# Will this change to a Trainium2 kernel pass its check?

The kernel runs 3 model parts in a row (amd135, samvit, qwen05) on the 8 cores of one Trainium2 chip. It is written with Tile and Bass and kept as a source tree under src/, which a build step joins into one file. The check builds it, runs it in the instruction-level simulator with the race detector on, and compares the outputs with a reference. The source before the change passes.

## The change

~~~diff
--- a/src/amd135/attend.py
+++ b/src/amd135/attend.py
@@ -33,5 +33,5 @@
     softmax.mixed(k, 3 * r + 2, 2, 12 * r + 12)
     for g in range(GROUPS):
         for w in range(WINDOWS):
-            softmax.weights(k, 12 * r + 4 * g + w, columns.width(w))
+            softmax.weights(k, 12 * r + 4 * g + w, 128 - 32 * w, 32 if w == 1 else 0)
 
--- a/src/amd135/columns.py
+++ b/src/amd135/columns.py
@@ -2,7 +2,7 @@
 from src.common import softmax
 from src.common.pe import add
 HALVES = (slice(0, 64), slice(64, 128))
-PARTS = {0: [(0, 128)], 1: [(32, 64), (64, 128)], 2: [(64, 128)], 3: [(96, 128)]}
+FIRST = (0, 0, 64, 96)
 def scores(k, r, g, w):
     t, s, pe = k.t, k.s, k.pe
     m, n = 12 * r + 4 * g + w, 128 - 32 * w
@@ -27,7 +27,8 @@
     last.then_inc(s.st, 1)
 def values(k, r, g, w):
     t, s, pe = k.t, k.s, k.pe
-    m, n = 12 * r + 4 * g + w, 128 - 32 * w
+    m, lo = 12 * r + 4 * g + w, FIRST[w]
+    n = 128 - lo
     pe.wait_ge(s.ex, m + 1)
     if w == 0:
         pe.wait_ge(s.va, r + 1)
@@ -39,13 +40,9 @@
             hl = 2 * hd + a
             v0 = 65 * (4 * g + hl)
             for u in range(2):
-                for lo, hi in PARTS[w]:
-                    at = hd * 2 * n + u * n + lo - 32 * w
-                    lhsT = t.pT[:, m % 3, a, at : at + hi - lo]
-                    first = w == 0 and hl == 0 and u == 0
-                    out = t.bank(3)[lo:hi, 65 * hl : 65 * hl + 65]
-                    last = add(pe, out, lhsT, t.vg[:, 2 * w + u, v0 : v0 + 65], start=first, stop=w == 3 and hl == 3 and u == 1)
+                at = (2 * hd + u) * n
+                out = t.bank(3)[lo:128, 65 * hl : 65 * hl + 65]
+                first, end = w == 0 and hl == 0 and u == 0, w == 3 and hl == 3 and u == 1
+                last = add(pe, out, t.pT[:, m % 4, a, at : at + n], t.vg[:, 2 * w + u, v0 : v0 + 65], start=first, stop=end)
     last.then_inc(s.pvd, 1)
-def width(w):
-    return 4 * (128 - 32 * w)
 
--- a/src/common/arena.py
+++ b/src/common/arena.py
@@ -32,12 +32,12 @@
     ("mE", [2, 6], BF, None),
     ("mL", [6], BF, None),
     ("mT", [3, P], BF, None),
-    ("pT", [3, 2, 512], BF, None),
+    ("pT", [4, 2, 512], BF, None),
     ("rs4", [3, 4], F32, None),
     ("mix", [768], BF, None),
     ("mixT", [6, P], BF, None),
-    ("sg", [2, 512], BF, None),
-    ("hid", [2, 768], BF, None),
+    ("sg", [2, 512], BF, "@pT"),
+    ("hid", [2, 768], BF, "@pT+4096"),
     ("hidT", [24, P], BF, None),
     ("stat", [16], F32, None),
     ("lnst", [16], F32, None),
@@ -78,13 +78,14 @@
     ("yb", [7, 16], BF, "@pT+3904"),
     ("yo", [896], BF, "@pT+4160"),
     ("tabA", [384], F32, "@hidT"),
-    ("tabT", [640], F32, "@ra"),
     ("tabB", [512], F32, "@hidT+1536"),
     ("tq", [1], F32, "@hidT+3584"),
     ("vrow", [P], BF, "@hidT+3648"),
     ("cs2", [2, 32], BF, "@hidT+3904"),
     ("knock", [16], BF, "@hidT+4096"),
     ("knocks", [8, 16], BF, "@hidT+4160"),
+    ("tabT", [640], F32, "@ring+110592"),
+    ("vrow2", [P], BF, "@ring+113152"),
 ]
 BANKS = 8
 class Arena:
--- a/src/common/consts.py
+++ b/src/common/consts.py
@@ -2,11 +2,9 @@
 from concourse import bass
 from src.common.kinds import ALU, BF, CORES, F32, NEG, P
 VECS = [
-    ("amd135_g_a", 0, 0, 6), ("amd135_g_m", 0, 6, 6), ("amd135_g_a", 1, 12, 6), ("amd135_g_m", 1, 18, 6),
-    ("samvit_g_a", None, 24, 6), ("samvit_b_a", None, 30, 6), ("samvit_g_m", None, 36, 6), ("samvit_b_m", None, 42, 6),
-    ("samvit_b_q", None, 48, 6), ("samvit_b_k", None, 54, 6),
-    ("qwen05_g_a", None, 60, 7), ("qwen05_g_m", None, 67, 7), ("qwen05_b_q", None, 74, 7),
-    ("qwen05_b_k", None, 81, 1), ("qwen05_b_v", None, 82, 1),
+    ("samvit_g_a", 24, 6), ("samvit_b_a", 30, 6), ("samvit_g_m", 36, 6), ("samvit_b_m", 42, 6), ("samvit_b_q", 48, 6),
+    ("samvit_b_k", 54, 6), ("qwen05_g_a", 60, 7), ("qwen05_g_m", 67, 7), ("qwen05_b_q", 74, 7), ("qwen05_b_k", 81, 1),
+    ("qwen05_b_v", 82, 1),
 ]
 COS, NVEC = 83, 85
 BROWS = [("samvit_b_v", 0, 1), ("samvit_b_o", 1, 1), ("samvit_b_up", 2, 4), ("samvit_b_down", 6, 1)]
@@ -28,53 +26,66 @@
     return a, b, c, d
 def load(k):
     nc, t, ins = k.nc, k.t, k.ins
-    a, b, c, d = tables(nc)
-    me = nc.sync.partition_id()
+    a, b, c, k.tab_turn = tables(nc)
     x = ins["amd135_x"][:, :].rearrange("(j r i) f -> r j i f", r=CORES, i=16)
-    nc.sync.dma_start(t.xb[:], x[me])
-    me2 = nc.scalar.partition_id()
+    nc.sync.dma_start(t.xb[:], x[nc.sync.partition_id()])
     nc.scalar.dma_start(t.tabA[:], a[:, :])
+    for i, name in enumerate(("amd135_g_a", "amd135_g_m")):
+        nc.scalar.dma_start(t.vrow[12 * i : 12 * i + 12, :], ins[name][:, :].rearrange("l (n p) -> (l n) p", p=P))
+    me = nc.scalar.partition_id()
     for j, name in enumerate(("amd135_cos", "amd135_sin")):
         turn = ins[name][:, :].rearrange("(j r i) f -> r j i f", r=CORES, i=16)
-        nc.scalar.dma_start(t.cs2[:, j], turn[me2])
-    for name, layer, col, n in VECS:
-        src = ins[name][:] if layer is None else ins[name][layer]
-        nc.gpsimd.dma_start(t.vrow[col : col + n, :], src.rearrange("(n p) -> n p", p=P))
-    for i, name in enumerate(("qwen05_cos", "qwen05_sin")):
-        src = bass.AP(tensor=ins[name][:, :].tensor, offset=0, ap=[[32, 1], [0, 4], [1, 32]])
-        nc.gpsimd.dma_start(t.vrow[COS + i : COS + i + 1, :].rearrange("p (n e) -> p n e", n=4), src)
-    nc.scalar.dma_start(t.tabT[:], d[:, :])
+        nc.scalar.dma_start(t.cs2[:, j], turn[me])
+    nc.scalar.dma_start(t.tq[:], c[me])
     nc.scalar.dma_start(t.tabB[:], b[:, :].broadcast_to([P, 512]))
-    nc.scalar.dma_start(t.tq[:], c[me2])
-    nc.gpsimd.memset(t.brow[:], 0.0)
-    for name, row, n in BROWS:
-        nc.gpsimd.dma_start(t.brow[row : row + n, :], ins[name][:].rearrange("(n f) -> n f", f=768))
-    parity = nc.sync.partition_id() % 2
-    bias = ins["samvit_pos_bias"][:, :]
-    for a_half in range(2):
-        src = bass.AP(tensor=bias.tensor, offset=2047 * a_half + 896 - 128 * parity, ap=[[1, P], [4094, 6], [1, 256]])
-        nc.sync.dma_start(t.hank[:, a_half], src)
 def build(k):
     nc, t = k.nc, k.t
     v = nc.vector
+    v.tensor_copy(t.eye[:], t.tabA[:].rearrange("p (n f) -> p n f", n=3))
+    nc.tensor.transpose(t.bank16(7)[:, 0:24], t.vrow[0:24, :], t.eye[0:24, 0, 0:24])
     v.tensor_copy(t.x[:], t.xb[:])
-    v.tensor_copy(t.eye[:], t.tabA[:].rearrange("p (n f) -> p n f", n=3))
+    v.tensor_copy(t.vecs[:, 0:24], t.bank16(7)[:, 0:24])
     v.tensor_copy(t.cs[:, 0:2], t.cs2[:])
     v.tensor_scalar(t.cs[:, 2:4], t.cs2[:], 0.125, None, ALU.mult)
     v.tensor_scalar(t.mask[:], t.tabB[:].rearrange("p (r i) -> p r i", r=8), t.tq[:], NEG, ALU.is_gt, ALU.mult)
     v.tensor_copy(t.maskw[:].rearrange("p u (r i) -> p u r i", r=8), t.mask[:, :, 0:32].rearrange("p r (u i) -> p u r i", u=2))
+    nc.gpsimd.memset(t.stat[:, 15:16], -0.5)
+    nc.gpsimd.memset(t.vA[:], 1.0)
+    nc.gpsimd.memset(t.mT[:], 0.0)
+    nc.gpsimd.memset(t.pT[:, 1], 0.0)
+    nc.gpsimd.memset(t.ones[:], 1.0)
+    nc.gpsimd.memset(t.ones32[:], 1.0)
+    nc.gpsimd.memset(t.brow[:], 0.0)
+def load_later(k):
+    t, s, ins, sp = k.t, k.s, k.ins, k.sp
+    for name, col, n in VECS:
+        sp.dma_start(t.vrow2[col - 24 : col - 24 + n, :], ins[name][:].rearrange("(n p) -> n p", p=P)).then_inc(s.lc, 16)
+    for i, name in enumerate(("qwen05_cos", "qwen05_sin")):
+        src = bass.AP(tensor=ins[name][:, :].tensor, offset=0, ap=[[32, 1], [0, 4], [1, 32]])
+        dst = t.vrow2[COS - 24 + i : COS - 23 + i, :].rearrange("p (n e) -> p n e", n=4)
+        sp.dma_start(dst, src).then_inc(s.lc, 16)
+    sp.dma_start(t.tabT[:], k.tab_turn[:, :]).then_inc(s.lc, 16)
+    for name, row, n in BROWS:
+        sp.dma_start(t.brow[row : row + n, :], ins[name][:].rearrange("(n f) -> n f", f=768)).then_inc(s.lb, 16)
+    parity = sp.partition_id() % 2
+    bias = ins["samvit_pos_bias"][:, :]
+    for a in range(2):
+        src = bass.AP(tensor=bias.tensor, offset=2047 * a + 896 - 128 * parity, ap=[[1, P], [4094, 6], [1, 256]])
+        sp.dma_start(t.hank[:, a], src).then_inc(s.lb, 16)
+def build_later(k):
+    t, s, v = k.t, k.s, k.dve
+    k.pe.wait_ge(s.lc, 16 * (len(VECS) + 3))
+    columns = t.bank16(7)[:, 0 : NVEC - 24]
+    k.pe.wait_ge(s.qt, 1)
+    k.pe.transpose(columns, t.vrow2[0 : NVEC - 24, :], t.eye[0 : NVEC - 24, 0, 0 : NVEC - 24]).then_inc(s.lv2, 1)
+    v.wait_ge(s.lv2, 1)
+    v.tensor_copy(t.vecs[:, 24:NVEC], columns).then_inc(s.lv2, 1)
     v.tensor_copy(t.turn[:], t.tabT[:].rearrange("p (n f) -> p n f", n=5))
     own = t.eye[:, 1, 0:2].unsqueeze(1).broadcast_to([P, 7, 2])
     v.tensor_scalar(t.mnew[:].rearrange("p (g b) -> p g b", b=2), own, -NEG, NEG, ALU.mult, ALU.add)
-    nc.gpsimd.memset(t.ones[:], 1.0)
-    nc.gpsimd.memset(t.ones32[:], 1.0)
-    nc.gpsimd.memset(t.vA[:], 1.0)
-    nc.gpsimd.memset(t.mT[:], 0.0)
-    nc.gpsimd.memset(t.stat[:, 15:16], -0.5)
-    columns = t.bank16(7)[:, 0:NVEC]
-    nc.tensor.transpose(columns, t.vrow[0:NVEC, :], t.eye[0:NVEC, 0, 0:NVEC])
-    v.tensor_copy(t.vecs[:, 0:NVEC], columns)
-    v.tensor_scalar(t.vecs[:, 48:54], t.vecs[:, 48:54], 0.125, None, ALU.mult)
+    v.wait_ge(s.lv2, 2)
+    v.tensor_scalar(t.vecs[:, 48:54], t.vecs[:, 48:54], 0.125, None, ALU.mult).then_inc(s.lv2, 1)
+    k.pe.wait_ge(s.lv2, 2)
 def gain(k, col):
     return lambda c0, c1: k.t.vecs[:, col + c0 : col + c1].unsqueeze(2).broadcast_to([P, c1 - c0, P])
 
--- a/src/common/signals.py
+++ b/src/common/signals.py
@@ -6,6 +6,7 @@
 gu sg hid th hT2 dn
 xa lxa y0a ly0 y1a ly1
 pk lpk pv lpv bn
+lc lb lv2
 kn ck cka ckv hq lhq
 qp qa qd qg pga pgb lpg y2a ly2
 ea ev ep eg es
--- a/src/common/softmax.py
+++ b/src/common/softmax.py
@@ -1,6 +1,7 @@
 from src.common.kinds import ACT, ALU, P, X
 from src.common.pe import add
 RING = 3
+KEPT = 4
 def open_unit(k, n):
     if n >= RING:
         k.pe.wait_ge(k.s.mxf, n - RING + 1)
@@ -13,13 +14,14 @@
     half = slice(64 * a, 64 * a + 64)
     one = k.t.eye[half, 1, r : r + 1].broadcast_to([64, P])
     add(k.pe, out.rearrange("p (u n) -> p u n", u=copies), one, mT[half].unsqueeze(1).broadcast_to([64, copies, n]))
-def weights(k, m, width):
+def weights(k, m, n, at=0):
     t, s = k.t, k.s
     k.act.wait_ge(s.st, m + 1)
-    if m >= RING:
-        k.act.wait_ge(s.pvd, m - RING + 1)
-    src = t.pair(2 + m % 2)[:].rearrange("p (a n) -> p a n", a=2)[:, :, 0:width]
-    k.act.activation(t.pT[:, m % RING, :, 0:width], src, ACT.Exp).then_inc(s.ex, 1)
+    if m >= KEPT:
+        k.act.wait_ge(s.pvd, m - KEPT + 1)
+    src = t.pair(2 + m % 2)[:].rearrange("p (a n) -> p a n", a=2)[:, :, 0 : 4 * n].rearrange("p a (h n) -> p a h n", n=n)
+    out = t.pT[:, m % KEPT, :, 0 : 4 * (n + at)].rearrange("p a (h n) -> p a h n", n=n + at)[:, :, :, at:]
+    k.act.activation(out, src, ACT.Exp).then_inc(s.ex, 1)
 def open_columns(k, m):
     if m >= 2:
         k.pe.wait_ge(k.s.ex, m - 1)
--- a/src/common/stream.py
+++ b/src/common/stream.py
@@ -1,4 +1,7 @@
 from src.common.arena import RING
+def fill_all(k, first, loads, used):
+    for i, pieces in enumerate(loads):
+        fill(k, first + i, pieces, used[i])
 def fill(k, n, pieces, used):
     assert len(pieces) == 2
     if used is not None:
--- a/src/samvit/attend.py
+++ b/src/samvit/attend.py
@@ -65,7 +65,7 @@
             hl = 2 * hd + a
             v0 = 65 * (4 * g + hl)
             for u in range(2):
-                lhsT = t.pT[:, m % 3, a, 256 * hd + 128 * u :][:, 0:128]
+                lhsT = t.pT[:, m % 4, a, 256 * hd + 128 * u :][:, 0:128]
                 out_ = t.bank(3)[:, 65 * hl : 65 * hl + 65]
                 last = add(pe, out_, lhsT, t.vp[:, u, v0 : v0 + 65], start=hl == 0 and u == 0, stop=hl == 3 and u == 1)
     last.then_inc(s.pvd, 1)
@@ -88,5 +88,5 @@
     out.turned(k, ROUND, 0)
     softmax.mixed(k, 3 * ROUND + 2, 2, FIRST_COLUMNS + 3)
     for g in range(3):
-        softmax.weights(k, FIRST_COLUMNS + g, 512)
+        softmax.weights(k, FIRST_COLUMNS + g, 128)
 
--- a/src/schedule.py
+++ b/src/schedule.py
@@ -22,7 +22,7 @@
 from src.samvit import qkv as sam_qkv
 from src.samvit import swap
 AMD135 = """ring kg vg kt eye mask maskw vecs cs csr x xb hT ra rb kr qr kT vA qT mE mL mT pT rs4 mix mixT sg hid hidT stat
-xs"""
+xs brow hank turn mnew tabT vrow2"""
 SAMVIT = "ring eye vecs brow hank x xb hT kT vA qT mE mT pT rs4 mix mixT hid hidT stat lnst xs kp vp kn kpos xq"
 QWEN05 = """ring eye vecs turn ones ones32 mnew stat kpos xq pgh pgx yq qx qa qs qm qh qk qc qg qn vt ma mb mc nm d28 qw qwn rq qo
 ph px sq hq yp ys yb yo"""
@@ -32,22 +32,40 @@
     with k.tc.collective(replica_groups=[list(range(CORES))], shared_outs=[t.knocks[:]], sems=1) as cc:
         inc = cc.remote_dma_broadcast_einops(t.knocks[:], t.knock[:], remote_sem=cc.sems[0], repeat="R p f -> S p R f")
         cc.wait_inc(cc.sems[0], inc, acquire=[t.knocks[:]], block_collective=True)
+def feed(k):
+    s = k.s
+    used = [None] * RING + plan.used(s, 0) + plan.used(s, 1)
+    for r in range(LAYERS):
+        n, loads = LOADS * r, list(plan.loads(k, r))
+        stream.fill_all(k, n, loads[0:3], used[n:])
+        if r == 0:
+            consts.load_later(k)
+        k.sp.wait_ge((s.vr0, s.vr1)[r], 16)
+        stream.fill_all(k, n + 3, loads[3:], used[n + 3 :])
+    n = sam_config.FIRST_LOAD
+    stream.fill_all(k, n, list(sam_plan.loads(k))[0:3], used[n:])
+def feed_more(k):
+    s = k.s
+    used, n = plan.used(s, 1)[2:] + sam_plan.used(s), sam_config.FIRST_LOAD + 3
+    loads = list(sam_plan.loads(k))[3:]
+    k.sp.wait_ge(s.xa, 16)
+    stream.fill_all(k, n, loads[0:3], used)
+    k.sp.wait_ge(s.pv, 16)
+    stream.fill_all(k, n + 3, loads[3:], used[3:])
+    cache.load(k)
+    stream.fill_all(k, q_config.FIRST_LOAD, q_plan.loads(k), used[6:])
 def amd135(k):
     s = k.s
     tensors = k.used(AMD135) + [k.y0_all[:, :, :]]
     with k.tc.tile_critical(done=k.ended(tensors, (s.ep, s.ea, s.ev, s.eg, s.es))):
-        used = [None] * RING
+        feed(k)
         for r in range(LAYERS):
-            for i, pieces in enumerate(plan.loads(k, r)):
-                stream.fill(k, LOADS * r + i, pieces, used[LOADS * r + i])
-            used += plan.used(s, r)
-        for i, pieces in enumerate(sam_plan.loads(k)):
-            stream.fill(k, sam_config.FIRST_LOAD + i, pieces, used[sam_config.FIRST_LOAD + i])
-        for r in range(LAYERS):
-            norm.rms(k, 2 * r, 2 * r, consts.gain(k, 12 * r), EPS)
+            norm.rms(k, 2 * r, 2 * r, consts.gain(k, 6 * r), EPS)
             qkv.products(k, r)
             qkv.turns(k, r)
             qkv.leave(k, r)
+            if r == 0:
+                consts.build_later(k)
             gather.keys_and_values(k, r)
             attend.emit(k, r)
             weight = lambda c, r=r: stream.row(k, *plan.narrow(r, plan.WO + c), 768)
@@ -57,7 +75,7 @@
             out.product(k, r, 1, weight)
             out.residual(k, r)
             gather.release(k, r)
-            norm.rms(k, 2 * r + 1, 2 * r + 1, consts.gain(k, 12 * r + 6), EPS)
+            norm.rms(k, 2 * r + 1, 2 * r + 1, consts.gain(k, 12 + 6 * r), EPS)
             mlp.emit(k, r)
             finish.residual(k, r, r == LAYERS - 1)
         finish.hand_over(k, 2 * LAYERS)
@@ -71,9 +89,7 @@
     s = k.s
     tensors = k.used(SAMVIT) + [k.y1_all[:, :, :]]
     with k.tc.tile_critical(done=k.ended(tensors, (s.ep, s.ea, s.ev, s.eg, s.es))):
-        cache.load(k)
-        for i, pieces in enumerate(q_plan.loads(k)):
-            stream.fill(k, q_config.FIRST_LOAD + i, pieces, ([(s.dn, 2)] + sam_plan.used(s))[i])
+        feed_more(k)
         sam_finish.begin(k)
         norm.layer(k, sam_config.NORM, 0, sam_config.X0, sam_config.G_A, sam_config.B_A, sam_config.EPS)
         sam_qkv.products(k)
@@ -126,8 +142,8 @@
     nc = k.nc
     k.y1_all = nc.dram_tensor("y1_all", [P, CORES, 768], BF)
     k.y0_all = nc.dram_tensor("y0_all", [P, CORES, 768], BF)
+    first_meeting(k)
     consts.load(k)
-    first_meeting(k)
     consts.build(k)
     amd135(k)
     out0 = k.outs[0][:, :].rearrange("(j r i) f -> j i r f", r=CORES, i=16)
~~~

## Review

The change moves sg and hid onto pT and tabT into ring, and splits the constant loads. This look is to find out where the arena places each tile and how large pT, ring and their overlays are.

~~~text
$ cat -n src/common/arena.py | sed -n '1,80p'
1	from concourse import mybir
2	from src.common.kinds import BF, F32, P
3	BYTES = {BF: 2, F32: 4}
4	RING, SLOT = 10, 6144
5	ROWS = [
6	    ("ring", [RING, SLOT], BF, None),
7	    ("kg", [8, 768], BF, None),
8	    ("vg", [8, 780], BF, None),
9	    ("kt", [6, 1024], BF, None),
10	    ("eye", [3, P], BF, None),
11	    ("mask", [8, 64], BF, None),
12	    ("maskw", [2, P], BF, None),
13	    ("vecs", [96], F32, None),
14	    ("brow", [768], BF, None),
15	    ("cs", [4, 32], F32, None),
16	    ("csr", [4, 32], F32, None),
17	    ("hank", [2, 6, 256], BF, None),
18	    ("turn", [5, P], BF, None),
19	    ("ones", [P], BF, None),
20	    ("ones32", [P], F32, None),
21	    ("mnew", [14], BF, None),
22	    ("x", [768], F32, None),
23	    ("xb", [768], BF, None),
24	    ("hT", [6, P], BF, None),
25	    ("ra", [768], BF, None),
26	    ("rb", [768], BF, None),
27	    ("kr", [768], BF, None),
28	    ("qr", [768], BF, None),
29	    ("kT", [6, P], BF, None),
30	    ("vA", [12, 65], BF, None),
31	    ("qT", [6, P], BF, None),
32	    ("mE", [2, 6], BF, None),
33	    ("mL", [6], BF, None),
34	    ("mT", [3, P], BF, None),
35	    ("pT", [3, 2, 512], BF, None),
36	    ("rs4", [3, 4], F32, None),
37	    ("mix", [768], BF, None),
38	    ("mixT", [6, P], BF, None),
39	    ("sg", [2, 512], BF, None),
40	    ("hid", [2, 768], BF, None),
41	    ("hidT", [24, P], BF, None),
42	    ("stat", [16], F32, None),
43	    ("lnst", [16], F32, None),
44	    ("xs", [768], BF, "@qr"),
45	    ("kp", [2, 768], BF, "@kt"),
46	    ("vp", [2, 780], BF, "@kt+3072"),
47	    ("kn", [4, 1024], BF, "@kg"),
48	    ("kpos", [4, 8, P], BF, "@vg"),
49	    ("xq", [768], BF, "@kr"),
50	    ("pgh", [8, 14], BF, "@rb"),
51	    ("pgx", [8, 14], F32, "@rb+256"),
52	    ("yq", [8, 112], F32, "@kt"),
53	    ("qx", [7, 2], F32, "@pT"),
54	    ("qa", [7, 2], F32, "@pT+64"),
55	    ("qs", [7, 2], F32, "@pT+128"),
56	    ("qm", [8], F32, "@pT+192"),
57	    ("qh", [7, 2], BF, "@pT+256"),
58	    ("qk", [9, 2], BF, "@pT+320"),
59	    ("qc", [30], F32, "@pT+384"),
60	    ("qg", [14, 2], BF, "@pT+512"),
61	    ("qn", [2], BF, "@pT+576"),
62	    ("vt", [P], BF, "@pT+640"),
63	    ("ma", [28], F32, "@pT+896"),
64	    ("mb", [28], F32, "@pT+1024"),
65	    ("mc", [28], BF, "@pT+1152"),
66	    ("nm", [1], F32, "@pT+1216"),
67	    ("d28", [28], BF, "@pT+1280"),
68	    ("qw", [2, 224], BF, "@pT+1344"),
69	    ("qwn", [2, 14], BF, "@pT+2240"),
70	    ("rq", [28], F32, "@pT+2304"),
71	    ("qo", [7, 2], BF, "@pT+2432"),
72	    ("ph", [7, 2], BF, "@pT+2496"),
73	    ("px", [7, 2], F32, "@pT+2560"),
74	    ("sq", [80], BF, "@pT+2624"),
75	    ("hq", [80], BF, "@pT+2816"),
76	    ("yp", [112], F32, "@pT+3008"),
77	    ("ys", [112], F32, "@pT+3456"),
78	    ("yb", [7, 16], BF, "@pT+3904"),
79	    ("yo", [896], BF, "@pT+4160"),
80	    ("tabA", [384], F32, "@hidT"),
~~~

The rows place ring at 10 slots of 6144 BF elements and 27 small tiles on pT; line 80 starts the tiles on hidT. This look is to find out how an overlay offset is resolved and whether the allocator checks sizes, lifetimes or total bytes.

~~~text
$ cat -n src/common/arena.py | sed -n '80,150p'
80	    ("tabA", [384], F32, "@hidT"),
81	    ("tabT", [640], F32, "@ra"),
82	    ("tabB", [512], F32, "@hidT+1536"),
83	    ("tq", [1], F32, "@hidT+3584"),
84	    ("vrow", [P], BF, "@hidT+3648"),
85	    ("cs2", [2, 32], BF, "@hidT+3904"),
86	    ("knock", [16], BF, "@hidT+4096"),
87	    ("knocks", [8, 16], BF, "@hidT+4160"),
88	]
89	BANKS = 8
90	class Arena:
91	    def __init__(self, nc):
92	        size, at = {}, {}
93	        top = 0
94	        for name, shape, kind, place in ROWS:
95	            n = BYTES[kind]
96	            for d in shape:
97	                n *= d
98	            size[name] = n
99	            if place is None:
100	                at[name] = top
101	                top += -(-n // 64) * 64
102	            else:
103	                host, _, more = place[1:].partition("+")
104	                at[name] = at[host] + int(more or 0)
105	        base = -(-nc.sbuf_base // 64) * 64
106	        self.slab = nc.alloc_sbuf_tensor("arena", [P, top + base - nc.sbuf_base], mybir.dt.uint8)
107	        self.names = [row[0] for row in ROWS]
108	        for name, shape, kind, _ in ROWS:
109	            setattr(self, name, nc.alloc_sbuf_tensor_at(name, [P, *shape], kind, offset=base + at[name]))
110	        self.pairs = [nc.alloc_psum_tensor(f"pair{i}", [P, 1024], F32) for i in range(BANKS // 2)]
111	    def bank(self, i):
112	        return self.pairs[i // 2][:, 512 * (i % 2) : 512 * (i % 2) + 512]
113	    def bank16(self, i):
114	        return self.bank(i).bitcast(BF)
115	    def pair(self, i):
116	        return self.pairs[i]
~~~

The rows put ring slot 9 at byte 110592 (9 x 6144 x 2), where the change places tabT. This look is to find out the schedule: what the build order is and which tiles each critical block claims.

~~~text
$ cat -n src/schedule.py | sed -n '1,80p'
1	from concourse import mybir
2	from src.amd135 import attend, finish, gather, mlp, plan, qkv
3	from src.amd135.config import EPS, LAYERS, LOADS
4	from src.common import consts, norm, out, stream
5	from src.common.arena import RING
6	from src.common.kinds import BF, CORES, P
7	from src.qwen05 import begin, cache
8	from src.qwen05 import config as q_config
9	from src.qwen05 import finish as q_finish
10	from src.qwen05 import mix as q_mix
11	from src.qwen05 import mlp as q_mlp
12	from src.qwen05 import norm as q_norm
13	from src.qwen05 import out as q_out
14	from src.qwen05 import plan as q_plan
15	from src.qwen05 import qkv as q_qkv
16	from src.qwen05 import scores as q_scores
17	from src.samvit import attend as sam_attend
18	from src.samvit import config as sam_config
19	from src.samvit import finish as sam_finish
20	from src.samvit import mlp as sam_mlp
21	from src.samvit import plan as sam_plan
22	from src.samvit import qkv as sam_qkv
23	from src.samvit import swap
24	AMD135 = """ring kg vg kt eye mask maskw vecs cs csr x xb hT ra rb kr qr kT vA qT mE mL mT pT rs4 mix mixT sg hid hidT stat
25	xs"""
26	SAMVIT = "ring eye vecs brow hank x xb hT kT vA qT mE mT pT rs4 mix mixT hid hidT stat lnst xs kp vp kn kpos xq"
27	QWEN05 = """ring eye vecs turn ones ones32 mnew stat kpos xq pgh pgx yq qx qa qs qm qh qk qc qg qn vt ma mb mc nm d28 qw qwn rq qo
28	ph px sq hq yp ys yb yo"""
29	def first_meeting(k):
30	    t, nc = k.t, k.nc
31	    nc.gpsimd.memset(t.knock[:], 0.0)
32	    with k.tc.collective(replica_groups=[list(range(CORES))], shared_outs=[t.knocks[:]], sems=1) as cc:
33	        inc = cc.remote_dma_broadcast_einops(t.knocks[:], t.knock[:], remote_sem=cc.sems[0], repeat="R p f -> S p R f")
34	        cc.wait_inc(cc.sems[0], inc, acquire=[t.knocks[:]], block_collective=True)
35	def amd135(k):
36	    s = k.s
37	    tensors = k.used(AMD135) + [k.y0_all[:, :, :]]
38	    with k.tc.tile_critical(done=k.ended(tensors, (s.ep, s.ea, s.ev, s.eg, s.es))):
39	        used = [None] * RING
40	        for r in range(LAYERS):
41	            for i, pieces in enumerate(plan.loads(k, r)):
42	                stream.fill(k, LOADS * r + i, pieces, used[LOADS * r + i])
43	            used += plan.used(s, r)
44	        for i, pieces in enumerate(sam_plan.loads(k)):
45	            stream.fill(k, sam_config.FIRST_LOAD + i, pieces, used[sam_config.FIRST_LOAD + i])
46	        for r in range(LAYERS):
47	            norm.rms(k, 2 * r, 2 * r, consts.gain(k, 12 * r), EPS)
48	            qkv.products(k, r)
49	            qkv.turns(k, r)
50	            qkv.leave(k, r)
51	            gather.keys_and_values(k, r)
52	            attend.emit(k, r)
53	            weight = lambda c, r=r: stream.row(k, *plan.narrow(r, plan.WO + c), 768)
54	            out.product(k, r, 0, weight)
55	            out.turn(k, r, 1)
56	            out.turned(k, r, 1)
57	            out.product(k, r, 1, weight)
58	            out.residual(k, r)
59	            gather.release(k, r)
60	            norm.rms(k, 2 * r + 1, 2 * r + 1, consts.gain(k, 12 * r + 6), EPS)
61	            mlp.emit(k, r)
62	            finish.residual(k, r, r == LAYERS - 1)
63	        finish.hand_over(k, 2 * LAYERS)
64	        k.sp.wait_ge(s.y0a, 32)
65	        for sem in (s.lk, s.lv, s.crl):
66	            k.pool.wait_ge(sem, 16 * LAYERS)
67	        k.pool.wait_ge(s.lxa, 16)
68	        k.pool.wait_ge(s.ly0, 4)
69	        k.close((s.dn, LAYERS), (s.hT2, 8), (s.x, 4))
70	def samvit(k):
71	    s = k.s
72	    tensors = k.used(SAMVIT) + [k.y1_all[:, :, :]]
73	    with k.tc.tile_critical(done=k.ended(tensors, (s.ep, s.ea, s.ev, s.eg, s.es))):
74	        cache.load(k)
75	        for i, pieces in enumerate(q_plan.loads(k)):
76	            stream.fill(k, q_config.FIRST_LOAD + i, pieces, ([(s.dn, 2)] + sam_plan.used(s))[i])
77	        sam_finish.begin(k)
78	        norm.layer(k, sam_config.NORM, 0, sam_config.X0, sam_config.G_A, sam_config.B_A, sam_config.EPS)
79	        sam_qkv.products(k)
80	        sam_qkv.leave(k)
~~~

The new tabT shares slot 9 of ring with the weight stream. This look is to find out how fill waits for a slot and which semaphore it raises.

~~~text
$ cat -n src/common/stream.py | sed -n '1,60p'
1	from src.common.arena import RING
2	def fill(k, n, pieces, used):
3	    assert len(pieces) == 2
4	    if used is not None:
5	        k.sp.wait_ge(*used)
6	    for at, src in pieces:
7	        rows, width = src.shape[1], src.shape[2]
8	        dst = k.t.ring[: src.shape[0], n % RING, at : at + rows * width].rearrange("p (r w) -> p r w", r=rows)
9	        k.sp.dma_start(dst, src).then_inc(k.s.ld[n % RING], 16)
10	def chunks(matrix, first, count):
11	    return matrix.rearrange("(c p) w -> p c w", p=128)[:, first : first + count]
12	def row(k, n, at, width):
13	    return k.t.ring[:, n % RING, at : at + width]
~~~

The arena resolves overlays by host offset plus bytes with no lifetime check, and fill writes slot n % 10 on k.sp after one optional wait, raising ld. This look is to find out the loads of a layer, the used list, and which load is the tenth.

~~~text
$ cat -n src/amd135/plan.py | sed -n '1,21p'
1	from src.amd135.config import LOADS
2	from src.common.stream import chunks
3	WK, WV, WQ, WO = 0, 6, 12, 18
4	def narrow(r, c):
5	    return LOADS * r + c // 8, 768 * (c % 8)
6	def hidden(r, base, c):
7	    return LOADS * r + base + c // 3, 2048 * (c % 3)
8	def down(r, c):
9	    return LOADS * r + 7 + c // 8, 768 * (c % 8)
10	def loads(k, r):
11	    w = {n: k.ins["amd135_w_" + n][r] for n in ("q", "k", "v", "o", "gate", "up", "down")}
12	    yield (0, chunks(w["k"], 0, 6)), (6 * 768, chunks(w["v"], 0, 2))
13	    yield (0, chunks(w["v"], 2, 4)), (4 * 768, chunks(w["q"], 0, 4))
14	    yield (0, chunks(w["q"], 4, 2)), (2 * 768, chunks(w["o"], 0, 6))
15	    for name in ("gate", "up"):
16	        for c in (0, 3):
17	            yield (0, chunks(w[name], c, 2)), (2 * 2048, chunks(w[name], c + 2, 1))
18	    for c in (0, 8):
19	        yield (0, chunks(w["down"], c, 4)), (4 * 768, chunks(w["down"], c + 4, 4))
20	def used(s, r):
21	    return [(s.qkv, 3 * r + 2), (s.qkv, 3 * r + 3), (s.o, r + 1)] + [(s.gu, 8 * r + 8)] * 4 + [(s.dn, r + 1)] * 2
~~~

The schedule showed LAYERS and LOADS in use but not their values. This look is to find out those values, the number of windows and the group count.

~~~text
$ cat -n src/amd135/config.py | sed -n '1,18p'
1	LAYERS = 2
2	LOADS = 9
3	EPS = 1e-6
4	PAIRS = 6
5	GROUPS = 3
6	WINDOWS = 4
7	UNITS = 21
8	ORDER = [
9	    ("E", 0), ("L", 0), ("E", 1), ("L", 1), ("E", 2), ("T", 0), ("L", 2), ("E", 3), ("L", 3), ("E", 4), ("T", 1),
10	    ("L", 4), ("E", 5), ("L", 5), ("T", 2),
11	]
12	def first_unit(kind, i):
13	    n = 0
14	    for what, j in ORDER:
15	        if (what, j) == (kind, i):
16	            return n
17	        n += 2 if what == "E" else 1
18	    raise KeyError((kind, i))
~~~

LOADS is 9 (config.py:2), used starts with ten None entries (schedule.py:39), so load 9 goes to slot 9, home of the new tabT, with no wait of its own. The changed feed waits on vr0 and vr1 before load 3 of each layer, a new block on the queue that also carries other transfers. This look is to find out who raises vr0 and vr1 and what else the gather puts on k.sp.

~~~text
$ cat -n src/amd135/gather.py | sed -n '1,22p'
1	from src.amd135.config import PAIRS
2	from src.common import exchange
3	def keys_and_values(k, r):
4	    t, s = k.t, k.s
5	    k.pool.wait_ge(s.kt, r + 1)
6	    if r:
7	        exchange.wait_credits(k, s.crd, r)
8	    exchange.gather(k, t.kg, t.kT[:].rearrange("p c n -> p (c n)"), (s.ka0, s.ka1)[r], s.lk)
9	    k.pool.wait_ge(s.va, r + 1)
10	    exchange.gather_rows(k, t.vg, t.vA[:].rearrange("p h e -> p (h e)"), (s.vr0, s.vr1)[r], s.lv)
11	    in_order(k, r)
12	def in_order(k, r):
13	    t, s = k.t, k.s
14	    k.pool.wait_ge((s.ka0, s.ka1)[r], exchange.ARRIVED)
15	    src = t.kg[:].rearrange("p r (h b i) -> p h b r i", h=PAIRS, b=8)
16	    for hp in range(PAIRS):
17	        out = t.kt[:, hp].rearrange("p (b r i) -> p b r i", b=8, r=8)
18	        k.pool.tensor_copy(out, src[:, hp]).then_inc(s.kl, 1)
19	def release(k, r):
20	    s = k.s
21	    k.pool.wait_ge(s.pvd, 12 * r + 12)
22	    exchange.give_credits(k, s.crd, s.crl)
~~~

The new build_later puts a PE transpose into bank 7 behind qt and a DVE copy before the gather. This look is to find out which banks qkv uses, who raises qt, and what it leaves on PE and DVE.

~~~text
$ cat -n src/amd135/qkv.py | sed -n '1,57p'
1	from src.amd135.plan import WK, WQ, WV, narrow
2	from src.common.kinds import ACT, ALU, P
3	from src.common.pe import flips, wide
4	from src.common.stream import row
5	def products(k, r):
6	    t, s, pe = k.t, k.s, k.pe
7	    ready = -1
8	    for i, first in enumerate((WK, WV, WQ)):
9	        for c in range(6):
10	            if i == 0 and c in (0, 3):
11	                pe.wait_ge(s.ht, 4 * r + (1 if c == 0 else 2))
12	            n, at = narrow(r, first + c)
13	            if n > ready:
14	                pe.wait_ge(s.ld[n % 10], 32 * (n // 10 + 1))
15	                ready = n
16	            last = wide(pe, t.pair(i), t.hT[:, c], row(k, n, at, 768), c == 0, c == 5)
17	        last.then_inc(s.qkv, 1)
18	        if i == 1:
19	            keys_side(k, r, 0)
20	    keys_side(k, r, 1)
21	def keys_side(k, r, which):
22	    t, s = k.t, k.s
23	    k.pe.wait_ge(s.kr, 2 * r + which + 1)
24	    src = (t.kr, t.qr)[which]
25	    flips(k.pe, t.bank16(6 + which), src, 0, 6, t.eye[:, 0]).then_inc(s.tk, 1)
26	def turns(k, r):
27	    t, s, v = k.t, k.s, k.dve
28	    v.wait_ge(s.rs, 2 * r + 1)
29	    v.tensor_scalar(t.csr[:], t.cs[:], t.stat[:, 1:2], None, ALU.mult).then_inc(s.cs, 1)
30	    for which, (bank, out) in enumerate(((0, t.kr), (2, t.qr))):
31	        v.wait_ge(s.qkv, 3 * r + (1, 3)[which])
32	        if which == 0:
33	            v.wait_ge(s.cs, r + 1)
34	        src = t.pair(bank)[:, 0:768].rearrange("p (h t e) -> p h t e", t=2, e=32)
35	        cos = t.csr[:, 2 * which].unsqueeze(1)
36	        sin = t.csr[:, 2 * which + 1].unsqueeze(1).broadcast_to([P, 12, 32])
37	        b = t.rb[:].rearrange("p (h t e) -> p h t e", t=2, e=32)
38	        a = t.ra[:].rearrange("p (h t e) -> p h t e", t=2, e=32)
39	        v.tensor_tensor(a, src, cos.unsqueeze(1).broadcast_to([P, 12, 2, 32]), ALU.mult)
40	        v.scalar_tensor_tensor(b[:, :, 0], src[:, :, 1], -1.0, sin, ALU.mult, ALU.mult)
41	        v.tensor_tensor(b[:, :, 1], src[:, :, 0], sin, ALU.mult).then_inc(s.rp, 1)
42	        v.wait_ge(s.rp, 2 * r + which + 1)
43	        v.tensor_tensor(out[:], t.ra[:], t.rb[:], ALU.add).then_inc(s.kr, 1)
44	def leave(k, r):
45	    t, s, a = k.t, k.s, k.act
46	    a.wait_ge(s.qkv, 3 * r + 2)
47	    a.wait_ge(s.rs, 2 * r + 1)
48	    if r:
49	        a.wait_ge(s.lv, 16 * r)
50	    src = t.pair(1)[:, 0:768].rearrange("p (h e) -> p h e", e=64)
51	    a.activation(t.vA[:, :, 0:64], src, ACT.Copy, scale=t.stat[:, 1:2]).then_inc(s.va, 1)
52	    a.wait_ge(s.tk, 2 * r + 1)
53	    if r:
54	        a.wait_ge(s.lk, 16 * r)
55	    a.copy(t.kT[:].rearrange("p c n -> p (c n)"), t.bank16(6)[:, 0:768]).then_inc(s.kt, 1)
56	    a.wait_ge(s.tk, 2 * r + 2)
57	    a.copy(t.qT[:].rearrange("p c n -> p (c n)"), t.bank16(7)[:, 0:768]).then_inc(s.qt, 1)
~~~

Slot 1 of pT now must keep zeros in the columns that the window-1 exponentials skip. The change gives window 1 one matmul from partition 0 over 128 columns instead of two. This look is to find out the column order that scores writes and the waits around st, pvd and bank 3.

~~~text
$ cat -n src/amd135/columns.py | sed -n '1,50p'
1	from src.amd135.config import UNITS, first_unit
2	from src.common import softmax
3	from src.common.pe import add
4	HALVES = (slice(0, 64), slice(64, 128))
5	PARTS = {0: [(0, 128)], 1: [(32, 64), (64, 128)], 2: [(64, 128)], 3: [(96, 128)]}
6	def scores(k, r, g, w):
7	    t, s, pe = k.t, k.s, k.pe
8	    m, n = 12 * r + 4 * g + w, 128 - 32 * w
9	    if w == 0:
10	        pe.wait_ge(s.kl, 6 * r + 2 * g + 2)
11	        pe.wait_ge(s.mxf, UNITS * r + first_unit("T", g) + 1)
12	    pair = softmax.open_columns(k, m)
13	    for hd in range(2):
14	        hp, base = 2 * g + hd, 2 * n * hd
15	        for u in range(2):
16	            for a, h in enumerate(HALVES):
17	                out = pair[:, 512 * a + base + u * n :][:, 0:n]
18	                kb = 2 * w + u
19	                add(pe, out, t.kt[h, hp, 128 * kb : 128 * kb + 128], t.qT[h, hp, 32 * w :], start=hd == 0 and u == 0)
20	        for a in range(2):
21	            out = pair[:, 512 * a + base :][:, 0 : 2 * n]
22	            softmax.add_maxima(k, out, a, hd, t.mT[:, g, 32 * w :], n, 2)
23	        for u in range(2):
24	            for a, h in enumerate(HALVES):
25	                out = pair[:, 512 * a + base + u * n :][:, 0:32]
26	                last = add(pe, out, t.maskw[h, u], t.eye[h, 1, 0:32], stop=hd == 1 and u == 1)
27	    last.then_inc(s.st, 1)
28	def values(k, r, g, w):
29	    t, s, pe = k.t, k.s, k.pe
30	    m, n = 12 * r + 4 * g + w, 128 - 32 * w
31	    pe.wait_ge(s.ex, m + 1)
32	    if w == 0:
33	        pe.wait_ge(s.va, r + 1)
34	        pe.wait_ge((s.vr0, s.vr1)[r], 16)
35	        if 3 * r + g:
36	            pe.wait_ge(s.mi, 3 * r + g)
37	    for hd in range(2):
38	        for a in range(2):
39	            hl = 2 * hd + a
40	            v0 = 65 * (4 * g + hl)
41	            for u in range(2):
42	                for lo, hi in PARTS[w]:
43	                    at = hd * 2 * n + u * n + lo - 32 * w
44	                    lhsT = t.pT[:, m % 3, a, at : at + hi - lo]
45	                    first = w == 0 and hl == 0 and u == 0
46	                    out = t.bank(3)[lo:hi, 65 * hl : 65 * hl + 65]
47	                    last = add(pe, out, lhsT, t.vg[:, 2 * w + u, v0 : v0 + 65], start=first, stop=w == 3 and hl == 3 and u == 1)
48	    last.then_inc(s.pvd, 1)
49	def width(w):
50	    return 4 * (128 - 32 * w)
~~~

The gather raises vr0 through gather_rows after va, with no wait on a DVE signal beyond those behind kt. This look is to find out what exactly raises vr0 and by how much, and what ARRIVED is.

~~~text
$ cat -n src/common/exchange.py | sed -n '1,12p'
1	from src.common.kinds import CORES
2	ARRIVED = 16
3	def gather(k, dst, src, arrived, left):
4	    k.pool.remote_dma_broadcast_einops(dst[:], src, remote_sem=arrived, local_sem=left, repeat="R p f -> S p R f")
5	def gather_rows(k, dst, src, arrived, left):
6	    k.pool.remote_dma_broadcast_einops(dst[:], src, remote_sem=arrived, local_sem=left, repeat="R (b i) f -> S (R i) b f", sizes={"i": 16})
7	def scatter_rows(k, dst, src, arrived, left):
8	    k.pool.remote_dma_broadcast_einops(dst, src, remote_sem=arrived, local_sem=left, rearrange="R (S i) f -> S (R i) f", sizes={"i": 16})
9	def give_credits(k, credit, left):
10	    k.pool.remote_sem_update_broadcast(remote_sem=credit, local_sem=left, replica_group_size=CORES)
11	def wait_credits(k, credit, rounds):
12	    k.pool.wait_ge(credit, ARRIVED * rounds)
~~~

The open point is slot 9: load 9 has the entry None at index 9 of used, and the wait for vr0 stands behind kt and va. Does the check report that write over tabT and vrow2?

## Verdict

1. The change puts tabT at ring+110592 and vrow2 at ring+113152. A slot is 6144 x 2 = 12288 bytes, so 110592 = 9 x 12288 and both lie in slot 9. Before, tabT was on ra and vrow on hidT, and consts.build read both ahead of the first block.
2. LOADS is 9, so load 9 is the first load of layer 1. fill writes slot 9 with pieces over bytes 0 to 12287. Its used entry is the tenth None (schedule.py:39), so it has no wait of its own.
3. Ahead of it in feed, k.sp waits only for vr0 >= 16. gather.py:5-10 sends vA after kt and va. kt follows tk and va follows qkv (qkv.py:46-55). Neither follows qt, lc or lv2.
4. build_later reads vrow2 on PE after lc and qt, and tabT on DVE after lv2. No wait on k.sp or Pool covers these reads, nor the lc transfers. Load 9 may overwrite both tiles: a data race. This weighs most.
5. pT slot 1 (bytes 2048 to 4095) stays outside sg (0 to 2047) and hid (4096 to 7167), and m % 4 is 1 for window 1, so its zeros survive. PE waits for qt before it reuses bank 7.
6. lb has no wait in the diff.

Forecast: data race.

## The check

~~~text
tile_stack_amd135_samvit_qwen05.py: 42 modules, 1543 lines
E   concourse.bass_interp.WorkerRaceCondition: Worker process crashed during simulation: 1 (exit code 1), 2 (exit code 1), 3 (exit code 1), 4 (exit code 1), 5 (exit code 1), 6 (exit code 1), 7 (exit code 1), 8 (exit code 1)
E   Worker 1 raised bass_rust.RaceCondition: Single-core race (core 0)
E   WRITE(timed_kernel/ring_94) without proper synchronization with prior op READ(timed_kernel/tabT_175) which is DVE instruction #21, but this WRITE is only synchronized with DVE instructions through #15. The current op is SDMA packets on HWDGE queue of SP (qSPDynamicHW) engines 0,1,2,3,4,5,6,7,8,9,10,11,12,13,14,15 (#39 on engine 0).
E   Prior Instruction I-390 : DVE TensorCopy out=[dt.bfloat16@timed_kernel/turn_106_set:[[640, 128], [1, 640]]] in=[dt.float32@timed_kernel/tabT_175_set:[[640, 128], [1, 640]]]  layer=timed_kernel
E   Current Instruction I-253 :  SP DMACopy out=[dt.bfloat16@timed_kernel/ring_94_set+55296:[[61440, 128], [768, 6], [1, 768]]] in=[dt.bfloat16@amd135_w_k_set+589824:[[768, 128], [98304, 6], [1, 768]]] queue=qSPDynamicHW mode=Copy oob_is_err=True cce_op=AluOpType.bypass single_packet=False ant_dge_precooked=True  update:S[ld9]+=16 layer=timed_kernel
E   Prior READ AP: PhysicalAccessPattern(ap=[[640, 128], [1, 640]], offset=0, dtype=dt.float32, dynamic_ap_info=None, memref='timed_kernel/tabT_175', memsetref='timed_kernel/tabT_175_set', shape_register=None, bass_ap=None)
E   Current WRITE AP: PhysicalAccessPattern(ap=[[61440, 128], [768, 6], [1, 768]], offset=55296, dtype=dt.bfloat16, dynamic_ap_info=None, memref='timed_kernel/ring_94', memsetref='timed_kernel/ring_94_set', shape_register=None, bass_ap=None)
E   Shadow view of prior READ:108
E   Shadow view of current WRITE:744
E   Prior Instruction Traceback:
E     File "test_sim_stack_amd135_samvit_qwen05.py", line 1161, in test_tile_stack_amd135_samvit_qwen05
E       _rtest()
E     File "test_sim_stack_amd135_samvit_qwen05.py", line 867, in test_tile_stack_amd135_samvit_qwen05
E       _ret = tile_stack_amd135_samvit_qwen05_kernel(tc, ins, outs)
E     File "src/main.py:13, in tile_stack_amd135_samvit_qwen05_kernel
E       schedule__run(common_ctx__Ctx(tc, ins, outs))
E     File "src/schedule.py:148, in schedule__run
E       schedule__amd135(k)
E     File "src/schedule.py:68, in schedule__amd135
E       common_consts__build_later(k)
E     File "src/common/consts.py:83, in common_consts__build_later
E       v.tensor_copy(t.turn[:], t.tabT[:].rearrange("p (n f) -> p n f", n=5))
E   Current Instruction Traceback:
E     File "test_sim_stack_amd135_samvit_qwen05.py", line 1161, in test_tile_stack_amd135_samvit_qwen05
E       _rtest()
E     File "test_sim_stack_amd135_samvit_qwen05.py", line 867, in test_tile_stack_amd135_samvit_qwen05
E       _ret = tile_stack_amd135_samvit_qwen05_kernel(tc, ins, outs)
E     File "src/main.py:13, in tile_stack_amd135_samvit_qwen05_kernel
E       schedule__run(common_ctx__Ctx(tc, ins, outs))
E     File "src/schedule.py:148, in schedule__run
E       schedule__amd135(k)
E     File "src/schedule.py:61, in schedule__amd135
E       schedule__feed(k)
E     File "src/schedule.py:40, in schedule__feed
E       common_stream__fill_all(k, n, loads[0:3], used[n:])
E     File "src/common/stream.py:4, in common_stream__fill_all
E       common_stream__fill(k, first + i, pieces, used[i])
E     File "src/common/stream.py:12, in common_stream__fill
E       k.sp.dma_start(dst, src).then_inc(k.s.ld[n % common_arena__RING], 16)
E   caused by RuntimeError: in instruction I-253: OpDebugInfo(OpDebugInfoData { op_name: None, tensorizer_id: None, filename: Some("tile_stack_amd135_samvit_qwen05.py"), lineno: Some(505), bass_funcname: Some("common_stream__fill"), kernel_name: Some("test_tile_stack_amd135_samvit_qwen05:timed_kernel"), 
E   (The other workers' errors are in this exception's `raised`, and on stderr.)
1 failed
~~~

## Finding the cause

The check answered that the write of load 9 into ring slot 9 is not ordered with the DVE read of tabT. The patch gives that load a wait on lv2. Does any other unordered pair remain, such as brow and hank, whose lb has no wait in the diff?

The message names the write of amd135_w_k of layer 1 (+589824) into ring at element 55296, slot 9 (9 x 6144), with ld9, against the DVE TensorCopy from tabT to turn in build_later. The write knows DVE through #15; the read is #21. The change placed tabT and vrow2 at ring+110592 and ring+113152, in slot 9. Load 9 is the first of layer 1, and its entry in used is the tenth None, so k.sp issues it after the wait for vr0. That wait follows kt and va in gather.py, not the copies queued in build_later. The last increment of lv2, to 3, comes from the DVE tensor_scalar behind the turn copy; DVE had waited for the PE transpose that reads vrow2, and PE for lc. A wait for lv2 at 3 orders load 9 after all of them.

~~~diff
--- a/src/schedule.py
+++ b/src/schedule.py
@@ -34,7 +34,7 @@
         cc.wait_inc(cc.sems[0], inc, acquire=[t.knocks[:]], block_collective=True)
 def feed(k):
     s = k.s
-    used = [None] * RING + plan.used(s, 0) + plan.used(s, 1)
+    used = [None] * (RING - 1) + [(s.lv2, 3)] + plan.used(s, 0) + plan.used(s, 1)
     for r in range(LAYERS):
         n, loads = LOADS * r, list(plan.loads(k, r))
         stream.fill_all(k, n, loads[0:3], used[n:])
~~~

The race on tabT should end, and vrow2 is covered by the same wait. No deadlock is expected, since lv2 reaches 3 without load 9. The check likely passes; the remaining doubt is brow and hank, which lean on the strongly ordered increments of later loads.

~~~text
tile_stack_amd135_samvit_qwen05.py: 42 modules, 1543 lines
E   concourse.bass_interp.WorkerRaceCondition: Worker process crashed during simulation: 2 (exit code 1), 3 (exit code 1), 4 (exit code 1), 5 (exit code 1), 8 (exit code 1)
E   Worker 2 raised bass_rust.SemaphoreRace: Pool (I-5822) clears semaphore 153:lb from 96 to 0 but is not ordered after these increments of it, which may then land after it:
E     SP (I-232) (incremented it to 16)
E     SP (I-233) (incremented it to 32)
E     SP (I-234) (incremented it to 48)
E     SP (I-235) (incremented it to 64)
E     SP (I-238) (incremented it to 80)
E     SP (I-239) (incremented it to 96)
E   (The other workers' errors are in this exception's `raised`, and on stderr.)
1 failed
~~~

The tabT race is no longer in the output; the answer on lb is that Pool clears it from 96 to 0 unordered with six increments from SP. The patch adds a Pool wait for 96 at the end of the first block. Does the check still report anything after that?

The message says that Pool (I-5822) clears lb from 96 to 0 without being ordered after six increments by SP. Those are the transfers of load_later: four rows of BROWS and two halves of hank, each adding 16, so 6 x 16 = 96. The change gave them then_inc(s.lb, 16) on k.sp, and the diff holds no wait for lb. Before, consts.load issued them outside the critical block, without lb. A Pool wait for lb at 96 beside the wait for lxa in amd135 orders the clear. It also stands ahead of the increment of eg in close.

~~~diff
--- a/src/schedule.py
+++ b/src/schedule.py
@@ -83,6 +83,7 @@
         for sem in (s.lk, s.lv, s.crl):
             k.pool.wait_ge(sem, 16 * LAYERS)
         k.pool.wait_ge(s.lxa, 16)
+        k.pool.wait_ge(s.lb, 96)
         k.pool.wait_ge(s.ly0, 4)
         k.close((s.dn, LAYERS), (s.hT2, 8), (s.x, 4))
 def samvit(k):
~~~

The SemaphoreRace on lb should end. The six transfers wait for nothing that Pool does later, so no deadlock is expected, and the check likely passes. If it fails, another new semaphore or order is the likely cause.

~~~text
tile_stack_amd135_samvit_qwen05.py: 42 modules, 1544 lines
Relative error of output 0 in the simulator: 5.999e-03
Relative error of output 1 in the simulator: 7.619e-03
Relative error of output 2 in the simulator: 8.393e-03
1 passed
~~~

The fix was run again with one part left out at a time (lines of the changed kernel):
- src/schedule.py:37: needed; without it: E   concourse.bass_interp.WorkerRaceCondition: Worker process crashed during simulation: 1 (exit code 1), 2 (exit code 1), 3 (exit code 1), 4 (exit code 1), 5 (exit code 1), 6 (exit code 1), 7 (exit c
- src/schedule.py:86: needed; without it: E   concourse.bass_interp.WorkerRaceCondition: Worker process crashed during simulation: 2 (exit code 1), 3 (exit code 1), 5 (exit code 1), 6 (exit code 1), 7 (exit code 1), 8 (exit code 1)

## Why

The change put tabT in ring slot 9 (src/common/arena.py). Load 9, the first of layer 1, had None in used, so k.sp had waited for vr0 but not for the DVE copy from tabT in build_later; the first run reported that write and read as a RaceCondition. With load 9 behind lv2 at 3, the next run reported a second fault instead: Pool cleared lb without order after six SP increments. A Pool wait for lb at 96 let the check pass, and leaving out either part made it fail.

The first try left brow and hank to later loads, with no wait for lb; that did not order Pool's clear after the lb increments.

In these runs, load 9 without its own wait held while tabT lay outside slot 9, raced once tabT lay there, and no longer raced behind lv2.

Read before the verdict: src/common/arena.py:1-80, src/common/arena.py:80-150, src/schedule.py:1-80, src/common/stream.py:1-60, src/amd135/plan.py:1-21, src/amd135/config.py:1-18, src/amd135/gather.py:1-22, src/amd135/qkv.py:1-57, src/amd135/columns.py:1-50, src/common/exchange.py:1-12.
